# Will this change to a Trainium2 kernel pass its check?

The kernel runs 3 model parts in a row (tinyllama, hgrn, minicpm2) on the 8 cores of one Trainium2 chip. It is written with Tile and Bass and kept as a source tree under src/, which a build step joins into one file. The check builds it, runs it in the instruction-level simulator with the race detector on, and compares the outputs with a reference. The source before the change passes.

## The change

~~~diff
--- a/src/common/arena.py
+++ b/src/common/arena.py
@@ -1,12 +1,12 @@
 from src.common.types import BF16, F32, U8
 AREAS = {
     "const": 7168,
-    "ring": 112640,
+    "ring": 111360,
     "early": 20480,
-    "flow": 9216,
+    "flow": 10496,
     "mix": 12288,
     "entry": 12416,
-    "parts": 12416,
+    "parts": 12288,
     "tail": 7424,
     "work": 18432,
 }
--- a/src/common/consts.py
+++ b/src/common/consts.py
@@ -18,7 +18,7 @@
     def identity(self):
         cx, nc = self.cx, self.cx.nc
         here = self.load(self.eye32, np.eye(128))
-        cx.dve.tick(nc.vector.memset(self.minus_half[:], -0.5))
+        self.half_ready = cx.dve.tick(nc.vector.memset(self.minus_half[:], -0.5))
         cx.hold(nc.vector, here)
         self.ready = cx.dve.tick(nc.vector.tensor_copy(self.eye[:], self.eye32[:]))
     def masks(self):
--- a/src/common/exchange.py
+++ b/src/common/exchange.py
@@ -1,5 +1,5 @@
 from src.common.order import Mark
-from src.common.types import I32
+from src.common.types import F32, I32
 class Exchange:
     ARRIVALS = 16
     def __init__(self, cx):
@@ -16,6 +16,10 @@
         end = Mark(done, pool.remote_dma_broadcast_local_sem_inc)
         self.sent.append((name, end))
         return Mark(arrived, self.ARRIVALS)
+    def open(self):
+        cx, t = self.cx, self.cx.consts.minus_half
+        every = cx.arena.tile("const", "hello", [128, 8, 1], F32)
+        self.opened = self.gather("hello", every[:], t[:], cx.consts.half_ready)
     def ends(self, *kinds):
         return [end for name, end in self.sent if name.startswith(kinds)]
     def finish(self):
--- a/src/common/stream.py
+++ b/src/common/stream.py
@@ -8,6 +8,9 @@
         for x in self.shape[1:]:
             n *= x
         return -(-n // 32) * 32
+class Gate:
+    def __init__(self, mark):
+        self.mark = mark
 class Stream:
     SEMS = 14
     def __init__(self, cx, loads):
@@ -29,8 +32,11 @@
             head = hi
     def advance(self):
         cx, nc = self.cx, self.cx.nc
-        while self.queue and (callable(self.queue[0]) or all(y.freed for y in self.queue[0].after)):
+        while self.queue and self._may_go(self.queue[0]):
             x = self.queue.pop(0)
+            if isinstance(x, Gate):
+                cx.hold(nc.sync, x.mark())
+                continue
             if callable(x):
                 x()
                 continue
@@ -48,7 +54,10 @@
                 nc.sync.dma_start(out=part(x.tile), in_=source).then_inc(self.sems[k], 16)
                 self.counts[k] += 16
             x.mark = Mark(self.sems[k], self.counts[k])
+    def _may_go(self, x):
+        return x.mark() is not None if isinstance(x, Gate) else callable(x) or all(y.freed for y in x.after)
     def get(self, name):
+        self.advance()
         x = self.loads[name]
         assert x.mark is not None, f"{name} has not been sent for"
         return x.tile, x.mark
--- a/src/hgrn/ffn_out.py
+++ b/src/hgrn/ffn_out.py
@@ -12,10 +12,6 @@
     cx.hold(nc.vector, m, s.x1[i])
     s.y1[i] = cx.dve.tick(nc.vector.tensor_tensor(p.y1[i][:], bank.f[:, 0:OWN], p.x1[:, i, :], ALU.add))
     cx.arena.wide.give(bank, s.y1[i])
-def send_rows(cx, s):
-    p = s.p
-    for i in range(3):
-        s.y0all[i] = cx.exchange.gather(f"y0r{i}", p.y0all[i][:], p.y0[i][:], s.y0[i])
-    for i in range(3):
-        s.y1all[i] = cx.exchange.gather(f"y1r{i}", p.y1all[i][:], p.y1[i][:], s.y1[i])
+def send_rows(cx, s, i):
+    s.y1all[i] = cx.exchange.gather(f"y1r{i}", s.p.y1all[i][:], s.p.y1[i][:], s.y1[i])
 
--- a/src/hgrn/plan.py
+++ b/src/hgrn/plan.py
@@ -6,11 +6,11 @@
     p.b_f, p.b_o = tile("const", "b_f2", [128, 2], F32), tile("const", "b_o2", [128, 192])
     p.cols = tile("const", "cols2", [128, 16], F32)
     p.y0T = [tile("entry", f"y0T{i}", [128, 8, 258], at=4128 * i) for i in three]
-    p.mixed = [tile("mix", f"mixed2_{i}", [128, 8, 192], at=4096 * i) for i in three]
-    p.x1all = [tile("parts", f"x1all2_{i}", [128, 8, 258], at=4128 * i) for i in three]
-    p.parts = [tile("mix", f"parts2_{i}", [128, 8, 192], at=4096 * i) for i in three]
-    p.y0all = [tile("entry", f"y0all{i}", [128, 8, 256], at=4128 * i) for i in three]
-    p.y1all = [tile("parts", f"y1all{i}", [128, 8, 192], at=4128 * i) for i in three]
+    p.y0all = [tile("mix", f"y0all{i}", [128, 8, 256], at=4096 * i) for i in three]
+    p.mixed = [tile("parts", f"mixed2_{i}", [128, 8, 192], at=4096 * i) for i in three]
+    p.x1all = [tile("entry", f"x1all2_{i}", [128, 8, 258], at=4128 * i) for i in three]
+    p.parts = [tile("parts", f"parts2_{i}", [128, 8, 192], at=4096 * i) for i in three]
+    p.y1all = [tile("entry", f"y1all{i}", [128, 8, 192], at=4128 * i) for i in three]
     p.gate = tile("work", "gate_a", [128, 3, 128], F32, at=8192), tile("work", "gate_b", [64, 3, 128], F32, at=9728)
     p.soft = tile("work", "soft_a", [128, 3, 128], F32, at=11264), tile("work", "soft_b", [64, 3, 128], F32, at=12800)
     p.hid = [tile("work", f"hid2_{i}", [128, 512], at=14336 + 1024 * i) for i in three]
--- a/src/hgrn/weights.py
+++ b/src/hgrn/weights.py
@@ -18,7 +18,7 @@
     return [r for n in ("g_a", "b_u", "b_f", "g_m") for r in own_rows("h_" + n, ins[n])]
 def bias(cx, p):
     sem = cx.tc.alloc_semaphore("b_o2_in")
-    cx.nc.sync.dma_start(out=p.b_o[:], in_=cx.inputs("hgrn")["b_o"][:].partition_broadcast(128)).then_inc(sem, 16)
+    cx.nc.gpsimd.dma_start(out=p.b_o[:], in_=cx.inputs("hgrn")["b_o"][:].partition_broadcast(128)).then_inc(sem, 16)
     p.b_o_in = Mark(sem, 16)
 def forget_bias(cx, s):
     cx.hold(cx.nc.vector, s.vectors.ready)
--- a/src/minicpm2/weights.py
+++ b/src/minicpm2/weights.py
@@ -24,7 +24,7 @@
     nc, ins = cx.nc, cx.inputs("minicpm2")
     sem = cx.tc.alloc_semaphore("minicpm2_rotary")
     for j, n in enumerate(("cos", "sin")):
-        nc.sync.dma_start(out=p.cs[:, j, :], in_=ins[n].rearrange("o e -> (o e)").partition_broadcast(N)).then_inc(sem, 16)
+        nc.scalar.dma_start(out=p.cs[:, j, :], in_=ins[n].rearrange("o e -> (o e)").partition_broadcast(N)).then_inc(sem, 16)
     p.cs_in = Mark(sem, 32)
 def shape_rotary(cx, p):
     dve = cx.nc.vector
--- a/src/schedule.py
+++ b/src/schedule.py
@@ -3,7 +3,7 @@
 from src.common.consts import Consts
 from src.common.context import Context
 from src.common.order import run, step, weave
-from src.common.stream import Stream
+from src.common.stream import Gate, Stream
 from src.common.vectors import Vectors
 from src.hgrn import ffn_in as h_in, ffn_out as h_out, gates as h_gates, output as h_output, plan as h_plan, weights as h_weights
 from src.minicpm2 import cache as m_cache, entry as m_entry, ffn as m_ffn, output as m_output, plan as m_plan, project as m_project, scores as m_scores, values as m_values, weights as m_weights
@@ -22,44 +22,57 @@
     t, h, m = SimpleNamespace(), SimpleNamespace(), SimpleNamespace()
     ti, hi, mi = cx.inputs("tinyllama"), cx.inputs("hgrn"), cx.inputs("minicpm2")
     cx.consts = Consts(cx)
-    late = t_weights.late_rows(cx, ti) + h_weights.late_rows(hi) + m_weights.late_rows(mi)
-    vectors = Vectors(cx, "late", late, cx.nc.sync)
+    vectors = Vectors(cx, "late", h_weights.late_rows(hi) + m_weights.late_rows(mi), cx.nc.scalar)
+    t.own = Vectors(cx, "own_g", t_weights.own_rows(cx, ti), cx.nc.gpsimd)
     t.gains = Vectors(cx, "gains", [(f"t_g_a{k}", ()) for k in range(16)], cx.nc.scalar, ti["g_a"].rearrange("(g n) -> g n", g=4), step=4)
     t.vectors = h.vectors = m.vectors = vectors
-    small = [lambda: t_weights.rotary(cx, t.p), vectors.load, lambda: h_weights.bias(cx, h.p), lambda: m_weights.rotary(cx, m.p)]
-    loads = t_weights.loads(cx, ti)
-    cx.stream = Stream(cx, loads[:6] + small + loads[6:] + h_weights.loads(hi) + m_weights.loads(mi))
+    gate = lambda d, i: Gate(lambda: d.get(i))
+    tl, hl, ml = t_weights.loads(cx, ti), h_weights.loads(hi), m_weights.loads(mi)
+    t.x1all, t.y0T, h.mixed, h.x1all, h.parts = {}, {}, {}, {}, {}
+    rotary = lambda: t_weights.rotary(cx, t.p)
+    cx.stream = Stream(cx, [*tl[:6], rotary, *tl[6:10], gate(t.x1all, 1), tl[10], *hl[:3], gate(t.y0T, 2), hl[3], gate(h.mixed, 0), hl[4], gate(h.mixed, 2), *ml[:3], gate(h.x1all, 2), *ml[3:]])
     t.p = t_plan.plan(cx)
     h.p = h_plan.plan(cx, t.p)
     m.p = m_plan.plan(cx, h.p)
-    for s, names in ((t, "r hT projected turned v qkT p_read pT_read attended mixT mixed x1 x1_turned x1all hid parts down y0T y0"), (h, "s mixed x1 x1_turned x1all hid parts y1 y0all y1all")):
+    for s, names in ((t, "r hT projected turned v qkT p_read pT_read attended mixT mixed x1 x1_turned hid parts down y0 y0all"), (h, "s x1 x1_turned hid y1 y1all")):
         for n in names.split():
             setattr(s, n, {})
     t.glu_done, t.next = None, h.p
-    h.y0T, h.y0, h.trailed, h.done, h.gate_free = t.y0T, t.y0, [None, None], [None, None], [None, None]
+    h.y0all, h.y0T, h.y0, h.trailed, h.done, h.gate_free = t.y0all, t.y0T, t.y0, [None, None], [None, None], [None, None]
     return t, h, m
 def body(cx, t, h, m):
     three = range(3)
     t.vectors.clear()
+    t.own.clear()
     cx.stream.advance()
     cx.consts.identity()
     t.gains.load()
     cx.consts.masks()
+    t.vectors.load()
+    m_weights.rotary(cx, m.p)
+    cx.exchange.open()
     t.gains.turn()
     for i in three:
         t_entry.entry(cx, t, i)
     t_weights.shape_rotary(cx, t.p)
     projects, attends, outputs, x1s, ins, outs, y0s = ([f(cx, t, i) for i in three] for f in (t_project.project, t_attend.attend, t_output.output, t_output.finish, t_in.ffn_in, t_out.ffn_out, t_out.finish))
+    t.own.load()
+    t_weights.own_columns(cx, t.p)
+    h_weights.bias(cx, h.p)
     step(*projects[:2])
     run(projects[0])
     step(projects[2])
     run(projects[1])
+    weave(attends[0], projects[2])
+    step(attends[1], attends[1])
+    run(outputs[0], attends[1])
     t.vectors.turn()
-    weave(attends[0], projects[2])
-    weave(outputs[0], attends[1])
-    weave(outputs[1], attends[2])
+    t.own.turn()
+    step(attends[2], attends[2])
+    run(outputs[1])
     step(x1s[0])
-    weave(outputs[2], x1s[0])
+    weave(attends[2], x1s[0])
+    run(outputs[2])
     step(x1s[1])
     t_in.join_columns(cx, t)
     weave(ins[0], x1s[1])
@@ -83,8 +96,8 @@
     weave(gates[1], y0s[2])
     h.msg_free = cx.exchange.ends("y0")
     h.flow_free = [t.y0[2]]
-    weave(h_output.output(cx, h, 0, 0, *part), m_cache.turn_keys(cx, m))
-    weave(h_output.output(cx, h, 1, 1, *part))
+    run(h_output.output(cx, h, 0, 0, *part))
+    run(h_output.output(cx, h, 1, 1, *part))
     run(gates[2])
     step(x1s[0])
     weave(h_output.output(cx, h, 2, 0, *cx.exchange.ends("s0")), x1s[0])
@@ -103,9 +116,11 @@
     m.early_free = [h.x1[2]]
     m_entry.entry(cx, m)
     m_project.clear_queries(cx, m)
-    h_out.finish(cx, h, 0)
-    h_out.finish(cx, h, 1)
-    h_out.send_rows(cx, h)
+    run(m_cache.turn_keys(cx, m))
+    for i in three[:2]:
+        h_out.finish(cx, h, i)
+    for i in three:
+        h_out.send_rows(cx, h, i)
     m_project.project(cx, m)
     m_scores.scores(cx, m)
     m_values.values(cx, m)
--- a/src/tinyllama/ffn_out.py
+++ b/src/tinyllama/ffn_out.py
@@ -23,4 +23,5 @@
     out = turn_out(cx, y, 256, p.y0m[i], s.vectors.col("h_g_a", 2), end, s.vectors.ready)
     stat = squares(cx, p.junk[:, 0:NEXT], y[:, 0:NEXT], p.y0m[i][:].bitcast(F32)[:, 128:129], end)
     s.y0T[i] = cx.exchange.gather(f"y0t{i}", s.next.y0T[i][:], p.y0m[i][:], out, stat)
+    s.y0all[i] = cx.exchange.gather(f"y0r{i}", s.next.y0all[i][:], y[:])
 
--- a/src/tinyllama/output.py
+++ b/src/tinyllama/output.py
@@ -12,17 +12,14 @@
         cx.stream.free("wo", cx.pe.now())
 def finish(cx, s, i):
     nc, p = cx.nc, s.p
-    xown, here = cx.stream.get("xown")
     bank, m = add_parts(cx, p.mixed[i], slice(0, T), s.mixed[i])
-    cx.hold(nc.vector, m, here, s.x1_turned.get(i - 2))
+    cx.hold(nc.vector, m, p.xown_in, s.x1_turned.get(i - 2))
     xb = p.xb[i % 2]
-    b = cx.dve.tick(nc.vector.tensor_tensor(xb[:], bank.f[:, 0:256], xown[:, i, :], ALU.add))
-    s.x1[i] = cx.dve.tick(nc.vector.tensor_tensor(p.x1[:, i, :], bank.f[:, 0:256], xown[:, i, :], ALU.add))
+    b = cx.dve.tick(nc.vector.tensor_tensor(xb[:], bank.f[:, 0:256], p.xown[:, i, :], ALU.add))
+    s.x1[i] = cx.dve.tick(nc.vector.tensor_tensor(p.x1[:, i, :], bank.f[:, 0:256], p.xown[:, i, :], ALU.add))
     cx.arena.wide.give(bank, s.x1[i])
-    if i == 2:
-        cx.stream.free("xown", s.x1[i])
     yield
-    end = turn_out(cx, xb, 256, p.x1m[i], s.vectors.col("t_g_m", 2), b, s.vectors.ready)
+    end = turn_out(cx, xb, 256, p.x1m[i], s.own.col("t_g_m", 2), b, s.own.ready)
     s.x1_turned[i] = cx.pe.now()
     stat = squares(cx, p.junk[:], p.x1[:, i, :], p.x1m[i][:].bitcast(F32)[:, 128:129], s.x1[i])
     s.x1all[i] = cx.exchange.gather(f"x1{i}", p.x1all[i][:], p.x1m[i][:], end, stat)
--- a/src/tinyllama/plan.py
+++ b/src/tinyllama/plan.py
@@ -23,9 +23,10 @@
     p.x1m = [tile("flow", f"x1m{i}", [128, 258]) for i in three]
     p.y0 = [tile("flow", f"y0_{i}", [128, 256]) for i in three]
     p.xb = [tile("flow", f"xb{i}", [128, 256]) for i in range(2)]
+    p.xown = tile("flow", "xown", [128, 3, 256])
     p.mixed = [tile("mix", f"mixed{i}", [128, 8, 256]) for i in three]
     p.x1all = [tile("entry", f"x1all{i}", [128, 8, 258]) for i in three]
-    p.parts = [tile("parts", f"parts{i}", [128, 8, 256], at=4128 * i) for i in three]
+    p.parts = [tile("parts", f"parts{i}", [128, 8, 256]) for i in three]
     p.wide_junk = tile("entry", "wide_junk", [128, 2048], at=0)
     p.stage = [tile("work", f"stage{i}", [128, 8, 256]) for i in range(2)]
     p.p = [tile("work", f"p{h}", [128, 384]) for h in range(4)]
--- a/src/tinyllama/weights.py
+++ b/src/tinyllama/weights.py
@@ -8,7 +8,6 @@
     x = [Load(f"x{i}", [128, D], [(lambda t: t[:], ins["x"][T * i : T * i + T, :])]) for i in range(TILES)]
     view = lambda n: ins[n].rearrange("(g p j) n -> p g (j n)", p=128, j=STEP)
     qkv = [Load(n, [128, 16, w], [(lambda t: t[:].rearrange("p (g j) n -> p g (j n)", j=STEP), view(n))]) for n, w in (("w_q", QUERY), ("w_k", KEYS), ("w_v", KEYS))]
-    rows = ins["x"].rearrange("(i p) n -> p i n", p=T)
     gu = [Load(n, [128, 16, FF], _rows_of_x1(ins[n])) for n in ("w_gate", "w_up")]
     down = ins["w_down"][0 : 128 * WHOLE, :].rearrange("(k p) n -> p k n", p=128)
     return [
@@ -17,15 +16,9 @@
         x[1],
         x[2],
         Load("wo", [128, 2, D], plain(ins["w_o"])),
-        Load("xown", [128, TILES, OWN], _own_columns(cx, rows)),
         *gu,
         Load("gu_half", [128, 16, 2 * HALF], []),
         Load("wd", [128, WHOLE + 1, D], [(lambda t: t[:, 0:WHOLE, :], down), (lambda t: t[0:HALF, WHOLE, :], ins["w_down"][128 * WHOLE : FF, :])]),
-    ]
-def _own_columns(cx, v):
-    return [
-        (lambda t: t[:, :, 0:NEXT], lambda e: v[:, :, bass.ds(cx.pid(e) * NEXT, NEXT)]),
-        (lambda t: t[:, :, NEXT:OWN], lambda e: v[:, :, bass.ds(cx.pid(e) * REST + NEXT_D, REST)]),
     ]
 def _rows_of_x1(w):
     first, rest = w[0:NEXT_D, :].rearrange("(c r) n -> r c n", r=NEXT), w[NEXT_D:D, :].rearrange("(c r) n -> r c n", r=REST)
@@ -35,12 +28,18 @@
         (lambda t: cut(t)[0:64, :, 1], first[128:NEXT]),
         (lambda t: cut(t)[64:128, :, 1], rest),
     ]
-def late_rows(cx, ins):
+def own_rows(cx, ins):
     g = ins["g_m"]
     return [
         ("t_g_m", [(slice(0, 128), lambda e: g[bass.ds(cx.pid(e) * NEXT, 128)])]),
         ("t_g_m+", [(slice(0, 64), lambda e: g[bass.ds(cx.pid(e) * NEXT + 128, 64)]), (slice(64, 128), lambda e: g[bass.ds(cx.pid(e) * REST + NEXT_D, 64)])]),
     ]
+def own_columns(cx, p):
+    pool, sem = cx.nc.gpsimd, cx.tc.alloc_semaphore("xown_in")
+    x, pid = cx.inputs("tinyllama")["x"].rearrange("(i p) n -> p i n", p=T), cx.pid(cx.nc.gpsimd)
+    pool.dma_start(out=p.xown[:, :, 0:NEXT], in_=x[:, :, bass.ds(pid * NEXT, NEXT)]).then_inc(sem, 16)
+    pool.dma_start(out=p.xown[:, :, NEXT:OWN], in_=x[:, :, bass.ds(pid * REST + NEXT_D, REST)]).then_inc(sem, 16)
+    p.xown_in = Mark(sem, 32)
 def rotary(cx, p):
     ins, sem = cx.inputs("tinyllama"), cx.tc.alloc_semaphore("tinyllama_rotary")
     for j, n in enumerate(("cos", "sin")):
~~~

## Review

The diff adds Exchange.open, moves y0 row sends into src/tinyllama/ffn_out.py and calls gather there without a mark for y[:]. The first question, from that hunk, is who calls gather, ends and msg_free across src/, and with which marks the send order is set.

~~~text
$ grep -rnE 'gather\(|exchange\.|msg_free|flow_free|early_free|\.sent\b' src
src/minicpm2/output.py:18:    s.x1all = cx.exchange.gather("x13", p.xall[1][:], p.xm[1][:], end, stat)
src/minicpm2/values.py:34:    s.mixall = cx.exchange.gather("mix3", p.mixall[:], p.mix[:].rearrange("p g i c -> p (g i c)"), end)
src/minicpm2/ffn.py:28:    s.hall = cx.exchange.gather("hid3", p.hall[:], p.hT[:], end)
src/minicpm2/ffn.py:38:    s.y2all = cx.exchange.gather("y2", p.y2all[:], p.y2[:], end)
src/minicpm2/entry.py:14:        cx.hold_pool(*s.early_free)
src/minicpm2/entry.py:20:    cx.hold(nc.vector, r, *s.early_free)
src/minicpm2/entry.py:24:    s.xall = cx.exchange.gather("x3", p.xall[0][:], p.xm[0][:], end, stat)
src/schedule.py:80:    part = cx.exchange.ends("part")
src/schedule.py:84:    h.msg_free = cx.exchange.ends("y0")
src/schedule.py:85:    h.flow_free = [t.y0[2]]
src/schedule.py:90:    weave(h_output.output(cx, h, 2, 0, *cx.exchange.ends("s0")), x1s[0])
src/schedule.py:96:    run(h_out.ffn_out(cx, h, 2, 1, *cx.exchange.ends("s1")))
src/schedule.py:97:    run(h_out.ffn_out(cx, h, 0, 0, *cx.exchange.ends("s2")))
src/schedule.py:98:    run(h_out.ffn_out(cx, h, 1, 1, *cx.exchange.ends("half2")))
src/schedule.py:103:    m.early_free = [h.x1[2]]
src/schedule.py:115:    cx.exchange.finish()
src/common/reduce.py:26:    return cx.exchange.scatter(name, every[:], stage[:].rearrange("p c n -> p (c n)"), *ends)
src/common/stream.py:18:        self.counts, self.sent = [0] * self.SEMS, 0
src/common/stream.py:40:            k = self.sent % self.SEMS
src/common/stream.py:41:            self.sent += 1
src/common/exchange.py:6:        self.cx, self.sent = cx, []
src/common/exchange.py:7:    def gather(self, name, every, mine, *after):
src/common/exchange.py:17:        self.sent.append((name, end))
src/common/exchange.py:20:        return [end for name, end in self.sent if name.startswith(kinds)]
src/tinyllama/ffn_out.py:11:    s.parts[i] = yield from send_partial(cx, f"part{i}", p.stage[i % 2], p.parts[i], groups_of(NEXT, REST), hid, rows, here, s.hid[i], *cx.exchange.ends(f"part{i - 2}", "mix"))
src/tinyllama/ffn_out.py:25:    s.y0T[i] = cx.exchange.gather(f"y0t{i}", s.next.y0T[i][:], p.y0m[i][:], out, stat)
src/tinyllama/output.py:10:    s.mixed[i] = yield from send_partial(cx, f"mix{i}", p.stage[i % 2], p.mixed[i], groups_of(NEXT, REST), lhs, [w[:, k, :] for k in range(2)], here, s.mixT[i], *cx.exchange.ends(f"mix{i - 2}"))
src/tinyllama/output.py:28:    s.x1all[i] = cx.exchange.gather(f"x1{i}", p.x1all[i][:], p.x1m[i][:], end, stat)
src/hgrn/ffn_out.py:18:        s.y0all[i] = cx.exchange.gather(f"y0r{i}", p.y0all[i][:], p.y0[i][:], s.y0[i])
src/hgrn/ffn_out.py:20:        s.y1all[i] = cx.exchange.gather(f"y1r{i}", p.y1all[i][:], p.y1[i][:], s.y1[i])
src/hgrn/output.py:15:    cx.hold_pool(s.y0[i], p.b_o_in, *s.flow_free)
src/hgrn/output.py:19:            cx.hold_pool(*s.msg_free)
src/hgrn/output.py:28:    cx.hold(nc.scalar, *s.msg_free)
src/hgrn/output.py:32:    s.x1all[i] = cx.exchange.gather(f"x1_2{i}", p.x1all[i][:], p.x1m[i][:], end, stat, s.x1m_clear)
~~~

The grep listed the gather calls and their marks, and showed that ends('y0') in src/schedule.py:84 takes names by prefix, which now also covers y0r. The question, from Exchange.open in the diff, is how gather counts arrivals and what it waits for.

~~~text
$ cat -n src/common/exchange.py | sed -n '1,60p'
1	from src.common.order import Mark
2	from src.common.types import I32
3	class Exchange:
4	    ARRIVALS = 16
5	    def __init__(self, cx):
6	        self.cx, self.sent = cx, []
7	    def gather(self, name, every, mine, *after):
8	        return self._send(name, every, mine, after, repeat="R p f -> S p R f")
9	    def scatter(self, name, every, mine, *after):
10	        return self._send(name, every, mine, after, rearrange="R p (S f) -> S p R f")
11	    def _send(self, name, every, mine, after, **pattern):
12	        cx, pool = self.cx, self.cx.nc.gpsimd
13	        arrived, done = (cx.tc.alloc_semaphore(f"{name}_{end}") for end in ("in", "out"))
14	        cx.hold(pool, *after)
15	        pool.remote_dma_broadcast_einops(every.bitcast(I32), mine.bitcast(I32), remote_sem=arrived, local_sem=done, **pattern)
16	        end = Mark(done, pool.remote_dma_broadcast_local_sem_inc)
17	        self.sent.append((name, end))
18	        return Mark(arrived, self.ARRIVALS)
19	    def ends(self, *kinds):
20	        return [end for name, end in self.sent if name.startswith(kinds)]
21	    def finish(self):
22	        self.cx.hold(self.cx.nc.gpsimd, *self.ends(""))
~~~

The diff reorders the schedule in src/schedule.py and moves three of the four small loads off the stream. The question is which order of steps stands around these hunks, with the lines that the diff leaves out.

~~~text
$ cat -n src/schedule.py | sed -n '10,89p'
10	from src.tinyllama.config import NEXT, NEXT_D
11	from src.tinyllama import attend as t_attend, entry as t_entry, ffn_in as t_in, ffn_out as t_out, output as t_output, plan as t_plan, project as t_project, weights as t_weights
12	def build(tc, ins, outs):
13	    cx = Context(tc, ins, outs)
14	    with cx.stack:
15	        t, h, m = states(cx)
16	        done = {}
17	        with tc.tile_critical(name="layers", done=done):
18	            body(cx, t, h, m)
19	            finished(cx, done, h, m)
20	        stores(cx, h, m)
21	def states(cx):
22	    t, h, m = SimpleNamespace(), SimpleNamespace(), SimpleNamespace()
23	    ti, hi, mi = cx.inputs("tinyllama"), cx.inputs("hgrn"), cx.inputs("minicpm2")
24	    cx.consts = Consts(cx)
25	    late = t_weights.late_rows(cx, ti) + h_weights.late_rows(hi) + m_weights.late_rows(mi)
26	    vectors = Vectors(cx, "late", late, cx.nc.sync)
27	    t.gains = Vectors(cx, "gains", [(f"t_g_a{k}", ()) for k in range(16)], cx.nc.scalar, ti["g_a"].rearrange("(g n) -> g n", g=4), step=4)
28	    t.vectors = h.vectors = m.vectors = vectors
29	    small = [lambda: t_weights.rotary(cx, t.p), vectors.load, lambda: h_weights.bias(cx, h.p), lambda: m_weights.rotary(cx, m.p)]
30	    loads = t_weights.loads(cx, ti)
31	    cx.stream = Stream(cx, loads[:6] + small + loads[6:] + h_weights.loads(hi) + m_weights.loads(mi))
32	    t.p = t_plan.plan(cx)
33	    h.p = h_plan.plan(cx, t.p)
34	    m.p = m_plan.plan(cx, h.p)
35	    for s, names in ((t, "r hT projected turned v qkT p_read pT_read attended mixT mixed x1 x1_turned x1all hid parts down y0T y0"), (h, "s mixed x1 x1_turned x1all hid parts y1 y0all y1all")):
36	        for n in names.split():
37	            setattr(s, n, {})
38	    t.glu_done, t.next = None, h.p
39	    h.y0T, h.y0, h.trailed, h.done, h.gate_free = t.y0T, t.y0, [None, None], [None, None], [None, None]
40	    return t, h, m
41	def body(cx, t, h, m):
42	    three = range(3)
43	    t.vectors.clear()
44	    cx.stream.advance()
45	    cx.consts.identity()
46	    t.gains.load()
47	    cx.consts.masks()
48	    t.gains.turn()
49	    for i in three:
50	        t_entry.entry(cx, t, i)
51	    t_weights.shape_rotary(cx, t.p)
52	    projects, attends, outputs, x1s, ins, outs, y0s = ([f(cx, t, i) for i in three] for f in (t_project.project, t_attend.attend, t_output.output, t_output.finish, t_in.ffn_in, t_out.ffn_out, t_out.finish))
53	    step(*projects[:2])
54	    run(projects[0])
55	    step(projects[2])
56	    run(projects[1])
57	    t.vectors.turn()
58	    weave(attends[0], projects[2])
59	    weave(outputs[0], attends[1])
60	    weave(outputs[1], attends[2])
61	    step(x1s[0])
62	    weave(outputs[2], x1s[0])
63	    step(x1s[1])
64	    t_in.join_columns(cx, t)
65	    weave(ins[0], x1s[1])
66	    step(x1s[2])
67	    weave(outs[0], x1s[2])
68	    h_weights.forget_bias(cx, h)
69	    m_weights.shape_rotary(cx, m.p)
70	    run(ins[1])
71	    step(y0s[0])
72	    weave(outs[1], y0s[0])
73	    run(ins[2])
74	    step(y0s[1])
75	    weave(outs[2], y0s[1])
76	    h.glu_done = t.glu_done
77	    h.trail_free = [t.down[2]]
78	    h_gates.join_columns(cx, h)
79	    gates, x1s, ins = ([f(cx, h, i) for i in three] for f in (h_gates.gates, h_output.finish, h_in.ffn_in))
80	    part = cx.exchange.ends("part")
81	    run(gates[0])
82	    step(y0s[2])
83	    weave(gates[1], y0s[2])
84	    h.msg_free = cx.exchange.ends("y0")
85	    h.flow_free = [t.y0[2]]
86	    weave(h_output.output(cx, h, 0, 0, *part), m_cache.turn_keys(cx, m))
87	    weave(h_output.output(cx, h, 1, 1, *part))
88	    run(gates[2])
89	    step(x1s[0])
~~~

The schedule lines showed the small loads as callables in the Stream list, and _send puts its hold and its send on gpsimd with no handshake to the receiver. The question, from the Gate hunk, is how Stream places loads, treats list entries that are not loads, and reuses its semaphores.

~~~text
$ cat -n src/common/stream.py | sed -n '1,62p'
1	from src.common.order import Mark
2	class Load:
3	    def __init__(self, name, shape, pieces):
4	        self.name, self.shape, self.pieces = name, shape, pieces
5	        self.after, self.freed, self.mark, self.tile = [], None, None, None
6	    def bytes(self):
7	        n = 2
8	        for x in self.shape[1:]:
9	            n *= x
10	        return -(-n // 32) * 32
11	class Stream:
12	    SEMS = 14
13	    def __init__(self, cx, loads):
14	        self.cx, self.queue = cx, list(loads)
15	        loads = [x for x in loads if isinstance(x, Load)]
16	        self.loads = {x.name: x for x in loads}
17	        self.sems = [cx.tc.alloc_semaphore(f"stream{k}") for k in range(self.SEMS)]
18	        self.counts, self.sent = [0] * self.SEMS, 0
19	        size = cx.arena.end["ring"] - cx.arena.start["ring"]
20	        head, live = 0, []
21	        for x in loads:
22	            if head + x.bytes() > size:
23	                head = 0
24	            lo, hi = head, head + x.bytes()
25	            x.after = [y for a, b, y in live if a < hi and lo < b]
26	            left = [(a, min(b, lo), y) for a, b, y in live if a < lo] + [(max(a, hi), b, y) for a, b, y in live if b > hi]
27	            live = left + [(lo, hi, x)]
28	            x.tile = cx.arena.tile("ring", x.name, x.shape, at=lo)
29	            head = hi
30	    def advance(self):
31	        cx, nc = self.cx, self.cx.nc
32	        while self.queue and (callable(self.queue[0]) or all(y.freed for y in self.queue[0].after)):
33	            x = self.queue.pop(0)
34	            if callable(x):
35	                x()
36	                continue
37	            if not x.pieces:
38	                x.mark = [m for y in x.after for m in y.freed]
39	                continue
40	            k = self.sent % self.SEMS
41	            self.sent += 1
42	            if self.counts[k]:
43	                cx.hold(nc.sync, Mark(self.sems[k], self.counts[k]))
44	            for y in x.after:
45	                cx.hold(nc.sync, *y.freed)
46	            for part, source in x.pieces:
47	                source = source(nc.sync) if callable(source) else source
48	                nc.sync.dma_start(out=part(x.tile), in_=source).then_inc(self.sems[k], 16)
49	                self.counts[k] += 16
50	            x.mark = Mark(self.sems[k], self.counts[k])
51	    def get(self, name):
52	        x = self.loads[name]
53	        assert x.mark is not None, f"{name} has not been sent for"
54	        return x.tile, x.mark
55	    def free(self, name, *marks):
56	        self.loads[name].freed = marks
57	        self.advance()
~~~

The lines of src/common/stream.py showed that non-Load entries are skipped in placement, and each semaphore reuse is held first. The question, from the flow tile xown and the mix, entry and parts moves in the diff, is what src/tinyllama/plan.py places in those areas.

~~~text
$ cat -n src/tinyllama/plan.py | sed -n '1,60p'
1	from types import SimpleNamespace
2	from src.common.types import F32
3	def plan(cx):
4	    tile, three = cx.arena.tile, range(3)
5	    p = SimpleNamespace()
6	    p.cs = tile("const", "cs", [128, 3, 2, 32])
7	    p.cos, p.sin = tile("const", "cosf", [128, 3, 64], F32), tile("const", "sinf", [128, 3, 64], F32)
8	    p.cols = tile("const", "cols", [128, 32], F32)
9	    p.junk = tile("early", "junk", [128, 256], F32)
10	    p.hT = [tile("early", f"hT{i}", [128, 16, 128]) for i in three]
11	    p.qkT = tile("early", "qkT", [128, 3, 384])
12	    p.v = tile("early", "v", [128, 3, 64])
13	    p.first, p.second = (tile("early", n, [128, 5, 64], F32) for n in ("first", "second"))
14	    p.rot = [tile("early", f"rot{i}", [128, 6, 64]) for i in range(2)]
15	    cx.arena.reuse("early", 1024)
16	    p.glu = [tile("early", f"glu{i}", [128, 512], F32) for i in three]
17	    p.row = [tile("early", f"row{i}", [128, 128], F32) for i in three]
18	    cx.arena.reuse("early", 13312)
19	    p.hid = [tile("early", f"hid{i}", [128, 768]) for i in three]
20	    p.y0m = [tile("early", f"y0m{i}", [128, 258]) for i in three]
21	    p.mixT = [tile("flow", f"mixT{i}", [128, 256]) for i in three]
22	    p.x1 = tile("flow", "x1", [128, 3, 256], F32)
23	    p.x1m = [tile("flow", f"x1m{i}", [128, 258]) for i in three]
24	    p.y0 = [tile("flow", f"y0_{i}", [128, 256]) for i in three]
25	    p.xb = [tile("flow", f"xb{i}", [128, 256]) for i in range(2)]
26	    p.mixed = [tile("mix", f"mixed{i}", [128, 8, 256]) for i in three]
27	    p.x1all = [tile("entry", f"x1all{i}", [128, 8, 258]) for i in three]
28	    p.parts = [tile("parts", f"parts{i}", [128, 8, 256], at=4128 * i) for i in three]
29	    p.wide_junk = tile("entry", "wide_junk", [128, 2048], at=0)
30	    p.stage = [tile("work", f"stage{i}", [128, 8, 256]) for i in range(2)]
31	    p.p = [tile("work", f"p{h}", [128, 384]) for h in range(4)]
32	    p.pT = [tile("work", f"pT{h}", [128, 384]) for h in range(4)]
33	    return p
~~~

The question, from the area strings in the diff, is which tiles in src/ are placed in const, early, flow, mix, entry, parts and tail.

~~~text
$ grep -rnE 'tile\("(const|early|flow|mix|entry|parts|tail)"' src
src/minicpm2/plan.py:7:    p.cs = tile("const", "cs3", [N, 2, 32])
src/minicpm2/plan.py:8:    p.cos, p.sin = tile("const", "cosf3", [N, 64], F32), tile("const", "sinf3", [N, 64], F32)
src/minicpm2/plan.py:9:    p.cols = tile("const", "cols3", [ROWS, 16], F32)
src/minicpm2/plan.py:10:    p.xall = [tile("tail", f"xall3_{i}", [128, 8, 50]) for i in range(2)]
src/minicpm2/plan.py:11:    p.mixall = tile("tail", "mixall3", [64, 8, ROWS])
src/minicpm2/plan.py:12:    p.hall = tile("tail", "hall3", [120, 8, 4 * N])
src/minicpm2/plan.py:13:    p.y2all = tile("tail", "y2all", [N, 8, OWN])
src/minicpm2/plan.py:15:    p.xm = [tile("early", f"xm3_{i}", [128, 50]) for i in range(2)]
src/minicpm2/plan.py:16:    p.res = tile("early", "res3", [N, OWN], F32)
src/minicpm2/plan.py:17:    p.x1 = tile("early", "x1_3", [N, OWN], F32)
src/minicpm2/plan.py:18:    p.xb = tile("early", "xb3", [N, OWN])
src/minicpm2/plan.py:19:    p.mix = tile("early", "mix3", [64, GROUPS, PAIRS, 2])
src/minicpm2/plan.py:20:    p.hT = tile("early", "hT3", [120, 4 * N])
src/minicpm2/plan.py:21:    p.y2 = tile("early", "y2", [N, OWN])
src/common/consts.py:9:        self.eye32, self.eye = tile("const", "eye32", [128, 128], F32), tile("const", "eye", [128, 128])
src/common/consts.py:10:        self.mask32, self.mask = tile("const", "mask32", [128, 128], F32), tile("const", "mask", [128, 128])
src/common/consts.py:11:        self.own = tile("const", "own", [72, 24], F32)
src/common/consts.py:12:        self.minus_half = tile("const", "minus_half", [128, 1], F32)
src/common/vectors.py:6:        self.stage = cx.arena.tile("const", name + "_rows", [len(rows) // step, 128 * step])
src/common/vectors.py:7:        self.cols = cx.arena.tile("const", name + "_cols", [128, len(rows)], F32)
src/tinyllama/plan.py:6:    p.cs = tile("const", "cs", [128, 3, 2, 32])
src/tinyllama/plan.py:7:    p.cos, p.sin = tile("const", "cosf", [128, 3, 64], F32), tile("const", "sinf", [128, 3, 64], F32)
src/tinyllama/plan.py:8:    p.cols = tile("const", "cols", [128, 32], F32)
src/tinyllama/plan.py:9:    p.junk = tile("early", "junk", [128, 256], F32)
src/tinyllama/plan.py:10:    p.hT = [tile("early", f"hT{i}", [128, 16, 128]) for i in three]
src/tinyllama/plan.py:11:    p.qkT = tile("early", "qkT", [128, 3, 384])
src/tinyllama/plan.py:12:    p.v = tile("early", "v", [128, 3, 64])
src/tinyllama/plan.py:13:    p.first, p.second = (tile("early", n, [128, 5, 64], F32) for n in ("first", "second"))
src/tinyllama/plan.py:14:    p.rot = [tile("early", f"rot{i}", [128, 6, 64]) for i in range(2)]
src/tinyllama/plan.py:16:    p.glu = [tile("early", f"glu{i}", [128, 512], F32) for i in three]
src/tinyllama/plan.py:17:    p.row = [tile("early", f"row{i}", [128, 128], F32) for i in three]
src/tinyllama/plan.py:19:    p.hid = [tile("early", f"hid{i}", [128, 768]) for i in three]
src/tinyllama/plan.py:20:    p.y0m = [tile("early", f"y0m{i}", [128, 258]) for i in three]
src/tinyllama/plan.py:21:    p.mixT = [tile("flow", f"mixT{i}", [128, 256]) for i in three]
src/tinyllama/plan.py:22:    p.x1 = tile("flow", "x1", [128, 3, 256], F32)
src/tinyllama/plan.py:23:    p.x1m = [tile("flow", f"x1m{i}", [128, 258]) for i in three]
src/tinyllama/plan.py:24:    p.y0 = [tile("flow", f"y0_{i}", [128, 256]) for i in three]
src/tinyllama/plan.py:25:    p.xb = [tile("flow", f"xb{i}", [128, 256]) for i in range(2)]
src/tinyllama/plan.py:26:    p.mixed = [tile("mix", f"mixed{i}", [128, 8, 256]) for i in three]
src/tinyllama/plan.py:27:    p.x1all = [tile("entry", f"x1all{i}", [128, 8, 258]) for i in three]
(57 lines in all)
~~~

The first 40 of 57 area lines showed no minicpm2 tile in mix, entry or parts; that the change fills parts with 3 tiles of 4096 bytes follows from the hunk of src/tinyllama/plan.py. Exchange.open keeps the hello arrival in opened, which no printed line waits for; the question is which marks the end of the schedule waits for and what follows them.

~~~text
$ cat -n src/schedule.py | sed -n '86,150p'
86	    weave(h_output.output(cx, h, 0, 0, *part), m_cache.turn_keys(cx, m))
87	    weave(h_output.output(cx, h, 1, 1, *part))
88	    run(gates[2])
89	    step(x1s[0])
90	    weave(h_output.output(cx, h, 2, 0, *cx.exchange.ends("s0")), x1s[0])
91	    step(x1s[1])
92	    weave(ins[0], x1s[1])
93	    step(x1s[2])
94	    weave(ins[1], x1s[2])
95	    run(ins[2])
96	    run(h_out.ffn_out(cx, h, 2, 1, *cx.exchange.ends("s1")))
97	    run(h_out.ffn_out(cx, h, 0, 0, *cx.exchange.ends("s2")))
98	    run(h_out.ffn_out(cx, h, 1, 1, *cx.exchange.ends("half2")))
99	    m.hidden_free = cx.pe.now()
100	    cx.stream.free("wd2", m.hidden_free)
101	    h_out.finish(cx, h, 2)
102	    m.y1 = h.y1[2]
103	    m.early_free = [h.x1[2]]
104	    m_entry.entry(cx, m)
105	    m_project.clear_queries(cx, m)
106	    h_out.finish(cx, h, 0)
107	    h_out.finish(cx, h, 1)
108	    h_out.send_rows(cx, h)
109	    m_project.project(cx, m)
110	    m_scores.scores(cx, m)
111	    m_values.values(cx, m)
112	    m_output.output(cx, m)
113	    m_ffn.ffn_in(cx, m)
114	    m_ffn.ffn_out(cx, m)
115	    cx.exchange.finish()
116	def finished(cx, done, h, m):
117	    out = {}
118	    for x, mark in [(h.p.y0all[i], h.y0all[i]) for i in range(3)] + [(h.p.y1all[i], h.y1all[i]) for i in range(3)] + [(m.p.y2all, m.y2all)]:
119	        out[x.name] = x
120	        done[mark.sem, mark.value] = [x[:]]
121	    rest = [x[:] for x in cx.arena.placed if x.name not in out] + [b.tensor[:] for b in cx.arena.banks]
122	    for c in (cx.pe, cx.act, cx.dve, cx.pool):
123	        done[c.sem, c.count] = rest
124	def stores(cx, h, m):
125	    nc, outs = cx.nc, cx.outs
126	    for i in range(3):
127	        rows = slice(128 * i, 128 * i + 128)
128	        y0 = outs[0][rows, :]
129	        nc.sync.dma_start(out=y0[:, 0:NEXT_D].rearrange("t (c n) -> t c n", c=8), in_=h.p.y0all[i][:, :, 0:NEXT])
130	        nc.sync.dma_start(out=y0[:, NEXT_D:].rearrange("t (c n) -> t c n", c=8), in_=h.p.y0all[i][:, :, NEXT:])
131	    for i in range(3):
132	        rows = slice(128 * i, 128 * i + 128)
133	        nc.sync.dma_start(out=outs[1][rows, :], in_=h.p.y1all[i][:].rearrange("p c n -> p (c n)"))
134	    nc.sync.dma_start(out=outs[2][:, :], in_=m.p.y2all[:].rearrange("p c n -> p (c n)"))
~~~

The diff adds hello_in through alloc_semaphore, and no printed line yet showed how such a semaphore is released. The question is where lib/concourse defines alloc_semaphore and where semaphores are freed or cleared at the end of a scope.

~~~text
$ grep -rnE 'def alloc_semaphore|def free_semaphore|sem_clear|clear_sem|semaphore_range_clear|release_semaphore|_allocated_sem|clear_and_free' lib/concourse
(library or docs, not printed)
~~~

Lines 116-123 of src/schedule.py enter the arrivals of y0all, y1all and y2all and four engine counts in done; hello is absent. The search in lib/concourse pointed to lib/concourse/tile_rust.pyi lines 734, 751 and 825. The question is what alloc_semaphore there says of the release of hello_in.

~~~text
$ cat -n lib/concourse/tile_rust.pyi | sed -n '690,765p'
(library or docs, not printed)
~~~

Lines 734-737 of lib/concourse/tile_rust.pyi say that such a semaphore gets its clear at the close of the context, unless free_semaphores in a critical section does it sooner, so hello_in meets a clear that no printed wait precedes. The question is what docs/ says of remote increments against a clear, and whether two broadcasts of one sender arrive in order.

~~~text
$ grep -rnE 'remote_sem|remote_dma_broadcast|(clear|cleared).*(race|order|remote|increment|wait)|(race|unordered|not ordered).*(clear|sem)' docs
(library or docs, not printed)
~~~

The docs search pointed to docs/trainium-docs/programming-models/02-tile.md and docs/trainium-docs/engines/05-dma-engines.md, but gave no arrival order for two broadcasts of one sender. The question, from opened and the Gate entries, is whether src/ already waits for opened and where loads are got and freed.

~~~text
$ grep -rnE 'opened|Load\(|stream\.(get|free)\(' src
src/minicpm2/output.py:7:    w, here = cx.stream.get("wo3")
src/minicpm2/output.py:11:    cx.stream.free("wo3", m)
src/minicpm2/values.py:6:    v, here = cx.stream.get("v3")
src/minicpm2/values.py:28:    cx.stream.free("v3", m)
src/minicpm2/project.py:11:    w, here = cx.stream.get("wqkv3")
src/minicpm2/project.py:18:    cx.stream.free("wqkv3", m)
src/minicpm2/project.py:25:    kT, _ = cx.stream.get("kT3")
src/minicpm2/weights.py:13:        Load("k3", [128, N, BLOCKS * E], cache("k_past")),
src/minicpm2/weights.py:14:        Load("kT3", [128, PAIRS, 642], []),
src/minicpm2/weights.py:15:        Load("v3", [128, N, BLOCKS * E], cache("v_past")),
src/minicpm2/weights.py:16:        Load("wqkv3", [128, 12, QKV], qkv),
src/minicpm2/weights.py:17:        Load("wo3", [64, 8 * GROUPS, OWN], plain(ins["w_o"], p=64)),
src/minicpm2/weights.py:18:        Load("wgu3", [128, 12, 2 * FF], paired(ins["w_gate"], 0, FF, OWN) + paired(ins["w_up"], FF, FF, OWN)),
src/minicpm2/weights.py:19:        Load("wd3", [FF_ROWS, 32, OWN], [(lambda t: t[:].rearrange("p (c j) n -> p c (j n)", j=FF_BLOCKS), ins["w_down"].rearrange("(c p j) n -> p c (j n)", p=FF_ROWS, j=FF_BLOCKS))]),
src/minicpm2/ffn.py:10:    w, here = cx.stream.get("wgu3")
src/minicpm2/ffn.py:19:    cx.stream.free("wgu3", m)
src/minicpm2/ffn.py:31:    w, here = cx.stream.get("wd3")
src/minicpm2/ffn.py:34:    cx.stream.free("wd3", m)
src/minicpm2/cache.py:6:    k, here = cx.stream.get("k3")
src/minicpm2/cache.py:7:    kT, room = cx.stream.get("kT3")
src/minicpm2/cache.py:16:    cx.stream.free("k3", m)
src/minicpm2/scores.py:7:    kT, _ = cx.stream.get("kT3")
src/minicpm2/scores.py:19:    cx.stream.free("kT3", m)
src/schedule.py:100:    cx.stream.free("wd2", m.hidden_free)
src/tinyllama/ffn_out.py:8:    w, here = cx.stream.get("wd")
src/tinyllama/ffn_out.py:14:        cx.stream.free("wd", s.down[i])
src/tinyllama/output.py:8:    w, here = cx.stream.get("wo")
src/tinyllama/output.py:12:        cx.stream.free("wo", cx.pe.now())
src/tinyllama/output.py:15:    xown, here = cx.stream.get("xown")
src/tinyllama/output.py:23:        cx.stream.free("xown", s.x1[i])
src/tinyllama/project.py:11:        w, here = cx.stream.get(n)
src/tinyllama/project.py:16:            cx.stream.free(n, m)
src/tinyllama/weights.py:8:    x = [Load(f"x{i}", [128, D], [(lambda t: t[:], ins["x"][T * i : T * i + T, :])]) for i in range(TILES)]
src/tinyllama/weights.py:10:    qkv = [Load(n, [128, 16, w], [(lambda t: t[:].rearrange("p (g j) n -> p g (j n)", j=STEP), view(n))]) for n, w in (("w_q", QUERY), ("w_k", KEYS), ("w_v", KEYS))]
src/tinyllama/weights.py:12:    gu = [Load(n, [128, 16, FF], _rows_of_x1(ins[n])) for n in ("w_gate", "w_up")]
src/tinyllama/weights.py:19:        Load("wo", [128, 2, D], plain(ins["w_o"])),
src/tinyllama/weights.py:20:        Load("xown", [128, TILES, OWN], _own_columns(cx, rows)),
src/tinyllama/weights.py:22:        Load("gu_half", [128, 16, 2 * HALF], []),
src/tinyllama/weights.py:23:        Load("wd", [128, WHOLE + 1, D], [(lambda t: t[:, 0:WHOLE, :], down), (lambda t: t[0:HALF, WHOLE, :], ins["w_down"][128 * WHOLE : FF, :])]),
src/tinyllama/ffn_in.py:6:    half, room = cx.stream.get("gu_half")
(62 lines in all)
~~~

The clear of hello_in at the close of the context stands open against peers' increments. The question, from the clear named in lib/concourse/tile_rust.pyi lines 735-736 and the remote send in src/common/exchange.py line 15, is what lib/concourse says on remote increments that no wait has covered when a semaphore is cleared.

~~~text
$ grep -rnE '(remote|other cores?|peer).*(increment|inc\b).*(clear|wait|exit|end)|(clear|exit).*(remote|other core|peer).*(increment|arriv|send|sem)|remote_sem.*(wait|clear|arriv)' lib/concourse
(library or docs, not printed)
~~~

The src/ search printed no use of opened in its 40 of 62 lines, and the lib search gave no rule that orders peers' increments before a clear. Open are the hgrn tiles, the ring reuse and the gate positions. The question is whether the clear of hello_in, the heaviest open hazard, is what the check reports.

## Verdict

1. The change adds an early broadcast, hello, gates the sync queue, moves small loads to other queues, sends y0 rows early and moves tiles between mix, parts and entry.
2. Shared memory: src/tinyllama/plan.py lines 26 and 28 put three 4096-byte tiles each in mix and parts; the new y0all and hgrn mixed use that stride. Per-index reuse likely follows each exchange's inputs, but the hgrn readers were not opened, so this stays open.
3. Queues: src/common/stream.py lines 15 and 32-50 place Load entries only and issue in list order. A Gate stops later loads until its arrival. The hgrn load list was not read, so a deadlock or a different ring reuse stays open, likely harmless.
4. Semaphores: src/common/exchange.py lines 13-18 give each send its own arrival semaphore, incremented by the peers. The diff stores the hello Mark in self.opened and adds no wait on it. finish (lines 21-22) holds the local ends. src/schedule.py lines 116-123 enter the arrivals of y0all, y1all and y2all and the engine counts in done.
5. By lib/concourse/tile_rust.pyi lines 734-737 such a semaphore gets its clear at the close of the context, unless free_semaphores in a critical section does it sooner. No printed line orders the peers' increments of hello_in before that clear. Whether FIFO order of sends counts was not shown.
6. This risk weighs most: the clear likely races with remote increments of hello_in.

Forecast: semaphore race.

## The check

~~~text
tile_stack_tinyllama_hgrn_minicpm2.py: 44 modules, 1413 lines
E   concourse.bass_interp.WorkerRaceCondition: Worker process crashed during simulation: 3 (exit code 1), 4 (exit code 1), 5 (exit code 1), 6 (exit code 1), 7 (exit code 1), 8 (exit code 1)
E   Worker 3 raised bass_rust.SemaphoreRace: Pool (I-3863) clears semaphore 126:hello_in from 16 to 0 but is not ordered after these increments of it, which may then land after it:
E     core 2 (I-305) (incremented it to 2)
E     core 1 (I-305) (incremented it to 4)
E     core 5 (I-305) (incremented it to 6)
E     core 0 (I-305) (incremented it to 8)
E     core 4 (I-305) (incremented it to 10)
E     core 3 (I-305) (incremented it to 12)
E     core 6 (I-305) (incremented it to 14)
E     core 7 (I-305) (incremented it to 16)
E   (The other workers' errors are in this exception's `raised`, and on stderr.)
1 failed
~~~

## Finding the cause

The output answers the question: Pool clears hello_in from 16 to 0 without an order after the increments of cores 0 to 7. The question, from the hold in finish at src/common/exchange.py, is how hold is defined and whether a mark passed there becomes a wait on gpsimd.

~~~text
$ grep -rnE 'def hold|def hold_pool|wait_ge|opened|def finish' src
src/schedule.py:131:def finished(cx, done, h, m):
src/common/order.py:19:            engine.wait_ge(m.sem, m.value)
src/common/exchange.py:22:        self.opened = self.gather("hello", every[:], t[:], cx.consts.half_ready)
src/common/exchange.py:25:    def finish(self):
src/common/context.py:19:    def hold_pool(self, *marks):
src/tinyllama/ffn_out.py:15:def finish(cx, s, i):
src/tinyllama/output.py:13:def finish(cx, s, i):
src/hgrn/ffn_out.py:9:def finish(cx, s, i):
src/hgrn/output.py:13:def finish(cx, s, i):
~~~

The grep showed opened once, at src/common/exchange.py:22, and wait_ge once in src/, at src/common/order.py:19; it did not show where hold comes from. The question is whether src/common/order.py skips marks, or makes each Mark passed to it a wait of its own.

~~~text
$ cat -n src/common/order.py | sed -n '1,50p'
1	from collections import namedtuple
2	Mark = namedtuple("Mark", "sem value")
3	class Progress:
4	    def __init__(self, tc, name):
5	        self.sem, self.count = tc.alloc_semaphore(name), 0
6	    def tick(self, inst):
7	        inst.then_inc(self.sem, 1)
8	        self.count += 1
9	        return Mark(self.sem, self.count)
10	    def now(self):
11	        return Mark(self.sem, self.count) if self.count else None
12	class Holds:
13	    def __init__(self):
14	        self.passed = {}
15	    def __call__(self, engine, *marks):
16	        for m in marks:
17	            if m is None or self.passed.get((engine.engine, m.sem.name), 0) >= m.value:
18	                continue
19	            engine.wait_ge(m.sem, m.value)
20	            self.passed[engine.engine, m.sem.name] = m.value
21	def run(*stages):
22	    for s in stages:
23	        for _ in s:
24	            pass
25	def step(*stages):
26	    for s in stages:
27	        next(s, None)
28	def weave(main, *others):
29	    left = list(others)
30	    for _ in main:
31	        while left:
32	            if next(left[0], left) is left:
33	                left.pop(0)
34	                continue
35	            break
36	    run(*left)
~~~

The wait at src/common/order.py:19 is what a mark becomes, and hold_pool stands at src/common/context.py:19. The question is how cx.hold in that file reaches the wait.

~~~text
$ cat -n src/common/context.py | sed -n '1,50p'
1	from contextlib import ExitStack
2	from src.common.arena import Arena
3	from src.common.exchange import Exchange
4	from src.common.order import Holds, Progress
5	class Context:
6	    def __init__(self, tc, ins, outs):
7	        self.tc, self.nc, self.ins, self.outs = tc, tc.nc, ins, outs
8	        self.stack = ExitStack()
9	        self.arena = Arena(tc.nc, self.stack)
10	        self.hold = Holds()
11	        self.pe, self.act, self.dve, self.pool = (Progress(tc, n) for n in ("pe", "act", "dve", "pool"))
12	        self.exchange = Exchange(self)
13	        self.pids = {}
14	        self.stream = self.consts = self.squared = None
15	    def pid(self, engine):
16	        if engine.engine not in self.pids:
17	            self.pids[engine.engine] = engine.partition_id()
18	        return self.pids[engine.engine]
19	    def hold_pool(self, *marks):
20	        self.hold(self.nc.gpsimd, self.pool.now(), *marks)
21	    def inputs(self, layer):
22	        return {k[len(layer) + 1 :]: v for k, v in self.ins.items() if k.startswith(layer + "_")}
~~~

The message names hello_in, and opened is set in Exchange.open of the changed src/common/exchange.py. The question is which exact lines of finish there now hold the send ends, and where a hold on the arrival could join them.

~~~text
$ cat -n src/common/exchange.py | sed -n '1,30p'
1	from src.common.order import Mark
2	from src.common.types import F32, I32
3	class Exchange:
4	    ARRIVALS = 16
5	    def __init__(self, cx):
6	        self.cx, self.sent = cx, []
7	    def gather(self, name, every, mine, *after):
8	        return self._send(name, every, mine, after, repeat="R p f -> S p R f")
9	    def scatter(self, name, every, mine, *after):
10	        return self._send(name, every, mine, after, rearrange="R p (S f) -> S p R f")
11	    def _send(self, name, every, mine, after, **pattern):
12	        cx, pool = self.cx, self.cx.nc.gpsimd
13	        arrived, done = (cx.tc.alloc_semaphore(f"{name}_{end}") for end in ("in", "out"))
14	        cx.hold(pool, *after)
15	        pool.remote_dma_broadcast_einops(every.bitcast(I32), mine.bitcast(I32), remote_sem=arrived, local_sem=done, **pattern)
16	        end = Mark(done, pool.remote_dma_broadcast_local_sem_inc)
17	        self.sent.append((name, end))
18	        return Mark(arrived, self.ARRIVALS)
19	    def open(self):
20	        cx, t = self.cx, self.cx.consts.minus_half
21	        every = cx.arena.tile("const", "hello", [128, 8, 1], F32)
22	        self.opened = self.gather("hello", every[:], t[:], cx.consts.half_ready)
23	    def ends(self, *kinds):
24	        return [end for name, end in self.sent if name.startswith(kinds)]
25	    def finish(self):
26	        self.cx.hold(self.cx.nc.gpsimd, *self.ends(""))
~~~

The lines read show that a hold makes a wait_ge on the given engine for each mark not yet passed there, and that finish holds local ends without the arrival. The question is whether a hold on opened in finish orders the clear of hello_in after the increments of all 8 cores and lets the check pass.

The message says that Pool clears hello_in from 16 to 0 with no order after the increments by cores 0 to 7. Exchange.open, added at src/common/exchange.py lines 19-22, sends hello from every core, and each receiver counts 16, as ARRIVALS in line 4 says: the message shows 2 from each of 8 cores. Line 22 stores the returned Mark in self.opened; the grep over src/ for opened printed line 22 alone. finish, lines 25-26, holds the local ends of sends, which say nothing of messages that peers send to this core. Its hello_in is therefore cleared at the close of the context with no wait on its count. The assignment to self.opened without a later hold is the line of the change that set it off.

~~~diff
--- a/src/common/exchange.py
+++ b/src/common/exchange.py
@@ -23,5 +23,5 @@
     def ends(self, *kinds):
         return [end for name, end in self.sent if name.startswith(kinds)]
     def finish(self):
-        self.cx.hold(self.cx.nc.gpsimd, *self.ends(""))
+        self.cx.hold(self.cx.nc.gpsimd, self.opened, *self.ends(""))
 
~~~

Pool waits for hello_in to reach 16 in finish, after its own hello was sent, so the increments precede the clear and no deadlock is likely. The SemaphoreRace on hello_in should vanish and the check likely passes; a further fault that this stop hid remains possible.

~~~text
tile_stack_tinyllama_hgrn_minicpm2.py: 44 modules, 1413 lines
Relative error of output 0 in the simulator: 4.346e-03
Relative error of output 1 in the simulator: 6.054e-03
Relative error of output 2 in the simulator: 5.971e-03
1 passed
~~~

## Why

Exchange.open in src/common/exchange.py broadcasts hello from each core and stores the arrival mark in self.opened, on which the changed source had no wait. finish held the local ends of this core's own sends on gpsimd, and these did not order the increments of hello_in before its clear. Worker 3 raised SemaphoreRace: Pool clears hello_in from 16 to 0, not ordered after the increments by cores 0 to 7. Adding self.opened to the hold in finish was the sole edit, and the next check passed, so the two runs isolate this cause. In these runs the clear of hello_in failed while finish held local send ends alone, and held once Pool also waited there for the 16 arrivals.

Read before the verdict: src/common/exchange.py:1-60, src/schedule.py:10-89, src/common/stream.py:1-62, src/tinyllama/plan.py:1-60, src/schedule.py:86-150, lib/concourse/tile_rust.pyi:690-765.
